# Will this change to a Trainium2 kernel pass its check?

The kernel runs 3 model parts in a row (falcon, hunyuan, whisper) on the 8 cores of one Trainium2 chip. It is written with Tile and Bass and kept as a source tree under src/, which a build step joins into one file. The check builds it, runs it in the instruction-level simulator with the race detector on, and compares the outputs with a reference. The source before the change passes.

## The change

~~~diff
--- a/src/common/arena.py
+++ b/src/common/arena.py
@@ -11,6 +11,7 @@
         return f"{name}_{self.serial}"
     def tile(self, name, shape, dtype, offset):
         assert offset + bytes_of(shape, dtype) <= END, (name, shape, offset)
+        print("TILE", self._name(name), shape, offset, bytes_of(shape, dtype))
         return self.sbuf.tile(list(shape), dtype, name=self._name(name), offset=offset)
     def bank(self, name, shape, dtype, bank):
         return self.psum.tile(list(shape), dtype, name=self._name(name), offset=BANK * bank)
--- a/src/common/layout.py
+++ b/src/common/layout.py
@@ -48,12 +48,13 @@
     xot=(1, 2), mxt=(3,), acc=(0, 1, 2),
     cacc=(0, 1), cs=(3, 4, 7, 3, 0, 1, 4, 7), css=(2,), ctp=(5,), cpv=(6,), m2t=(2,), coacc=(0, 1, 7),
     mean=(3,), var=(4,), gps=(5, 6, 5), bps=(7,), xps=(6, 7),
-    up=(0, 1, 2, 3, 4, 5), dn=(0, 1, 2, 3, 4, 5), sum=(0,),
+    up=(0, 1, 2, 3, 4, 5), dn=(0, 1, 2, 3, 4, 0, 1, 2, 3, 4, 0, 1, 2, 3, 4, 2, 3, 4),
 )
 WHISPER = dict(memT=R1, w_up=R0, w_down=R0 + 12800, w_coO=R0 + 25600, w_coC=R0 + 28160)
 WHISPER_EARLY = EARLY + [(R4 + 9280, R4 + 17856), (R1 + 25344, R3)]
-WHISPER_KEPT = [(R3, E2), (R1 + 15360, R1 + 16896), (R5, R5 + 11072), (R1 + 16896, R1 + 25344), (R0 + 29440, R5),
-                (R4, R4 + 9280), (R4 + 17856, R0), (R2, R2 + 16896), (R2 + 19712, R1)]
+WHISPER_BESIDE = [(R3, E2), (R1 + 15360, R1 + 16896), (R5, R5 + 11072), (R4 + 17856, R0), (R0 + 31744, R5)]
+WHISPER_BEHIND = [(R1 + 16896, R1 + 25344), (R0 + 29440, R0 + 31744), (R4, R4 + 9280), (R2, R2 + 16896), (R2 + 19712, R1)]
+WHISPER_KEPT = WHISPER_BESIDE + WHISPER_BEHIND
 WHISPER_BANKS = dict(
     lnA=(5,), hT=(7, 5), b_qkv=(2,), xres=(3,), qk=(6,), v=(7,),
     qkT=(5,), qkcT=(7,), s=(6, 5, 7), sPT=(6,), smix=(5,),
@@ -82,6 +83,9 @@
     ffn = _of(HUNYUAN, w_up=16896, part=8448, w_down=16896, gate=5632, hid=9216, t4=6336, xb=2112, u3=4608,
               recv=33792, cAll=16896, rall=3072, x2tok=2112)
     _apart("whisper's first weights beside hunyuan's ffn", ffn + HUNYUAN_KEPT + WHISPER_EARLY)
+    down = _of(HUNYUAN, part=8448, w_down=16896, hid=9216, t4=6336, recv=33792, x2tok=2112)
+    down += _of(WHISPER, memT=15360)
+    _apart("whisper's first stages beside hunyuan's down projection", down + HUNYUAN_KEPT + WHISPER_EARLY + WHISPER_BESIDE)
     late = _of(WHISPER, memT=15360, w_up=12800, w_down=12800, w_coO=2560, w_coC=1280)
     outg = (HUNYUAN["outg"], HUNYUAN["outg"] + 2816)
     _apart("whisper's x beside its own tiles", late + WHISPER_KEPT + WHISPER_EARLY + [outg])
--- a/src/hunyuan/ffn.py
+++ b/src/hunyuan/ffn.py
@@ -1,7 +1,8 @@
 from src.common.base import ALU, AXX, BF, ENG, F32, block
 from src.common.evacuate import ACT, copy, gelu, hi_lo
 from src.common.ordering import scoped
-from src.common.tensor import accumulate, chain
+from src.common.tensor import accumulate
+from src.common.topology import arms
 from src.hunyuan.config import D, HALF, HT, KT, NT, SL
 def alloc_ffn(k):
     k.hid = k.at("hid", [128, HT, NT, 128], BF)
@@ -38,7 +39,8 @@
     for kt in range(KT):
         for ht in range(HT):
             up_matmul(k, ups[ht], 0, ht, [kt])
-    meanwhile()
+        if kt in meanwhile:
+            meanwhile[kt]()
     for ht in range(HT):
         up_finish(k, ups[ht], 0, ht)
 @scoped
@@ -46,38 +48,45 @@
     up = k.bank("up", [128, 8, HALF], F32)
     up_matmul(k, up, 1, ht)
     up_finish(k, up, 1, ht)
-@scoped
-def down_matmul(k, tt):
-    nc = k.nc
-    part = k.part.next()
-    for c0, c1 in ((0, 512), (512, 1024), (1024, D)):
-        d = k.bank("dn", [128, 512], F32)
-        k.wdn.moving(nc, d[:, 0:c1 - c0], lambda ht: k.hid[:, ht, tt, :], slice(c0, c1))
-        copy(nc, ACT, part[:, c0:c1], d[:, 0:c1 - c0])
-    k.exchange.broadcast(k.recv[tt][:], part[:], alone=tt == NT - 1, rearrange="R p (S n) -> S p R n", sizes={"n": SL})
-@scoped
-def down_finish(k, tt, on_pe=False):
-    nc = k.nc
-    r, o = k.recv[tt], k.o.next()
-    if not on_pe:
-        t4 = k.t4.next()
-        nc.vector.tensor_tensor(t4[:], r[:, 0:4, :], r[:, 4:8, :], ALU.add)
-        nc.vector.tensor_tensor(t4[:, 0:2, :], t4[:, 0:2, :], t4[:, 2:4, :], ALU.add)
-        nc.vector.tensor_tensor(t4[:, 0, :], t4[:, 0, :], t4[:, 1, :], ALU.add)
-        total, t = t4[:, 0, :], t4[:, 1, :]
-    else:
-        ps, t = k.bank("sum", [128, SL], F32), k.t4.next()[:, 0, :]
-        chain(nc, ps[:], [(k.ident[:], r[:, i, :]) for i in range(8)])
-        total = ps[:]
-    nc.vector.tensor_tensor(t, total, k.gsl[:], ALU.mult)
-    nc.vector.tensor_tensor(o[:], t, k.x2tok[:, tt, :], ALU.add)
-    gather_rows(k, tt, o)
-def gather_rows(k, tt, o):
-    rows = k.outg[tt]
-    store = lambda: rows.store(k.nc.sync, k.out[block(tt), :])
-    if tt == 0:
-        rows.share(k.exchange, o[:])
-        store()
-    else:
-        rows.to_rank0(k.exchange, o[:], own=True, then=store, engines=(ENG.Pool, ENG.SP))
+class Down:
+    def __init__(self, k):
+        self.k, self.parts = k, {}
+        self.units = {f"D{tt}{c}": (lambda tt=tt, c=c: self.chunk(tt, c)) for tt in range(NT) for c in range(3)}
+    def chunk(self, tt, c):
+        k, nc = self.k, self.k.nc
+        if c == 0:
+            self.parts[tt] = k.part.next()
+        part, cols = self.parts[tt], slice(512 * c, min(512 * c + 512, D))
+        d = k.bank("dn", [128, 512], F32)[:, 0:cols.stop - cols.start]
+        k.wdn.moving(nc, d, lambda ht: k.hid[:, ht, tt, :], cols)
+        def out():
+            copy(nc, ACT, part[:, cols], d)
+            if cols.stop == D:
+                k.exchange.broadcast(k.recv[tt][:], part[:], rearrange="R p (S n) -> S p R n", sizes={"n": SL})
+        return out
+    def tile(self, tt):
+        with self.k.nc.named_scope(f"down_tile{tt}"):
+            for c in range(3):
+                self.chunk(tt, c)()
+    def finish(self, tt):
+        k, nc = self.k, self.k.nc
+        with nc.named_scope(f"down_finish{tt}"):
+            r, o, t4 = k.recv[tt], k.o.next(), k.t4.next()
+            nc.vector.tensor_tensor(t4[:], r[:, 0:4, :], r[:, 4:8, :], ALU.add)
+            nc.vector.tensor_tensor(t4[:, 0:2, :], t4[:, 0:2, :], t4[:, 2:4, :], ALU.add)
+            nc.vector.tensor_tensor(t4[:, 0, :], t4[:, 0, :], t4[:, 1, :], ALU.add)
+            nc.vector.tensor_tensor(t4[:, 1, :], t4[:, 0, :], k.gsl[:], ALU.mult)
+            nc.vector.tensor_tensor(o[:], t4[:, 1, :], k.x2tok[:, tt, :], ALU.add)
+            if tt == 0:
+                k.outg[tt].share(k.exchange, o[:])
+                k.outg[tt].store(nc.sync, k.out[block(tt), :])
+            else:
+                k.outg[tt].to_rank0(k.exchange, o[:], own=True)
+    def store(self, *tts):
+        k = self.k
+        with k.nc.named_scope("down_store"):
+            for _, rank in arms(k.tc, ENG.SP):
+                if rank == 0:
+                    for tt in tts:
+                        k.outg[tt].store(k.nc.sync, k.out[block(tt), :])
 
--- a/src/hunyuan/plan.py
+++ b/src/hunyuan/plan.py
@@ -10,7 +10,7 @@
     alloc_cross, co_part, cq_group, cq_norm, cross_scores, cross_turn, cross_values, plan_text, text_gain, text_kv,
     text_norm, text_share, text_turn, turn_mix2,
 )
-from src.hunyuan.ffn import alloc_ffn, down_finish, down_matmul, prepare_up, up_first, up_second
+from src.hunyuan.ffn import alloc_ffn, prepare_up, up_first, up_second
 from src.hunyuan.mod import mod_finish, mod_matvec, plan_wmod, silu_cond
 from src.hunyuan.norm2 import centre, deviation, gate_rows, own_gate, residual_rows, split_gate
 from src.hunyuan.oproj import load_own_rows, o_group, residual_base, square, turn_mix
@@ -150,7 +150,7 @@
     co_part(k, accs, 8, KT)
     mod_finish(k, k.m345[:, :, 2 * KT:3 * KT], k.modT[:, 3 * KT:4 * KT], k.vecT[:, 3 * KT:4 * KT])
     split_gate(k)
-def ffn(k, load_next):
+def ffn_up(k, load_next):
     nc = k.nc
     centre(k)
     for g in (0, 4, 8):
@@ -168,17 +168,11 @@
     prepare_up(k, 0, KT)
     own_gate(k)
     load_next()
-    up_first(k, lambda: residual_rows(k))
+    up_first(k, {4: lambda: residual_rows(k)})
+    for ht in range(HT):
+        up_second(k, ht)
+def down_tiles(k):
     k.recv = [k.at("recv", [128, 8, SL], BF, plus=2816 * i) for i in range(NT)]
     k.outg = [Rows(k.at("outg", [128, 8, SL], BF, plus=2816 * i)) for i in range(NT)]
-    k.exchange.open(Block([*k.recv, *k.outg], 12))
-    for ht in range(HT):
-        up_second(k, ht)
-    for tt in range(NT):
-        if tt >= 2:
-            down_finish(k, tt - 2)
-        down_matmul(k, tt)
-    warm_pe(k, 11, 7)
-    down_finish(k, 4)
-    down_finish(k, 5, on_pe=True)
+    return [*k.recv, *k.outg]
 
--- a/src/schedule.py
+++ b/src/schedule.py
@@ -1,7 +1,9 @@
+from src.common.exchange import Block
 from src.falcon import plan as falcon
 from src.falcon.context import Falcon
 from src.hunyuan import plan as hunyuan
 from src.hunyuan.context import Hunyuan
+from src.hunyuan.ffn import Down
 from src.whisper import plan as whisper
 from src.whisper.context import Whisper
 from src.whisper.loads import load_first as load_whisper
@@ -13,10 +15,13 @@
     hunyuan.to_self_attention(h)
     hunyuan.to_x1(h)
     hunyuan.to_x2(h)
-    hunyuan.ffn(h, load_next=lambda: load_whisper(w))
+    hunyuan.ffn_up(h, load_next=lambda: load_whisper(w))
+    tiles = [*hunyuan.down_tiles(h), *whisper.receive_tiles(w)]
+    program.exchange.open(Block(tiles, 12 + 20))
     whisper.take_rows(w, h.outg[0])
     whisper.start(w)
-    whisper.to_x1(w)
-    whisper.to_cross_mix(w)
+    down = Down(h)
+    whisper.to_x1(w, down)
+    whisper.to_cross_mix(w, down)
     whisper.to_output(w)
 
--- a/src/whisper/background.py
+++ b/src/whisper/background.py
@@ -5,7 +5,7 @@
 from src.whisper.config import HF, NF, NK
 from src.whisper.vectors import vector_units
 def background(k):
-    clash = lambda pending, name: pending[:1] == "T" and name[0] != "T" and pending[1] == name[1]
+    clash = lambda pending, name: pending[:1] == "T" and name[0] not in "TD" and pending[1] == name[1]
     return Background(k.stream, kv_units(k), clash, lambda: k.last)
 def kv_units(k):
     nc = k.nc
--- a/src/whisper/loads.py
+++ b/src/whisper/loads.py
@@ -22,10 +22,11 @@
     w_o = [Load(k.w_oO, [(k.w_oO[:, 0::2], wo[0:128]), (k.w_oO[:, 1::2], wo[192:320])])]
     w_o += [Load(k.w_oC, [(k.w_oC[:].rearrange("p q c -> p (q c)"), mid)])]
     w_qkv = [w.load(0) for w in k.w_qkv]
-    plan = [vectors(k), w_qkv, mem(0) + k.w_ck.loads(), mem(1, 2), w_o + mem(3)]
-    plan += [mem(4, 5) + k.w_cq.loads(), k.w_cv.loads()]
+    k.rest = [mem(3, 4), w_o + mem(5), k.w_cq.loads() + k.w_cv.loads()]
     k.first += [load.tile[:] for load in [*w_qkv, *k.w_ck.loads(), *k.w_cq.loads(), *k.w_cv.loads()]]
-    k.stream.section("whisper", plan)
+    k.stream.section("whisper", [vectors(k), w_qkv, mem(0) + k.w_ck.loads(), mem(1, 2)])
+def load_rest(k):
+    k.stream.section("whisper_rest", k.rest)
 def vectors(k):
     rows = [
         ("rowsA", D, ("g_a", "b_a")), ("rowsB", D, ("g_c", "b_c", "g_m", "b_m")),
--- a/src/whisper/plan.py
+++ b/src/whisper/plan.py
@@ -1,5 +1,4 @@
 from src.common.base import BF, F32, NC
-from src.common.exchange import Block
 from src.common.handover import Rows
 from src.whisper.background import background, swap_k, swap_v
 from src.whisper.config import CW, D, HF, NF, NK, T, TC
@@ -8,7 +7,7 @@
     co_projection, cross_mix, cross_norm, cross_out, cross_q, cross_q_tiles, cross_qc_tile, cross_scores,
     cross_softmax, cross_spread, cross_transpose, fold_cq, gather_cmix, spread_cq, swap_cq,
 )
-from src.whisper.loads import late_weights
+from src.whisper.loads import late_weights, load_rest
 from src.whisper.mlp import exchange_partials, final_residual, fold_up, gather_output, mlp, reduce_columns
 from src.whisper.project import o_projection, residual, residual_columns
 from src.whisper.self_attn import (
@@ -18,7 +17,7 @@
 from src.whisper.vectors import constants, feature_columns, late_constants, more_constants, qkv_bias, row_tables
 def take_rows(k, rows):
     k.x = rows.view(D, tokens=slice(0, T))
-def start(k):
+def receive_tiles(k):
     k.qkc_in = k.keep("qkc_in", [T, 2, 32], BF)
     k.cqc = k.keep("cqc", [T, 64], BF)
     k.MO = k.keep("MO", [128, NC, T], BF)
@@ -39,26 +38,36 @@
     shared = [
         k.qkc_in, k.cqc, k.MO, k.MC, k.X1, k.kx, k.kcr, k.vr, k.vo, k.CO, k.CM, k.X2, k.ST1, k.ST2, k.Y3, k.OUT,
     ]
+    k.first += [t[:] for t in shared if t is not k.OUT]
+    return shared
+def start(k):
     k.nc.scalar.preload_act_table_set("natural_log_exp_and_others")
     core_registers(k)
     constants(k)
-    k.exchange.open(Block(shared, 20))
-    k.first += [t[:] for t in shared if t is not k.OUT]
-def to_x1(k):
+def to_x1(k, down):
     k.bg = background(k)
+    k.bg.units.update(down.units)
     run, warm = k.bg.run, lambda n, bank=4: keep_warm(k, n, bank)
-    ln1_normalize(k)
+    down.tile(0)
+    down.tile(1)
     k.lnA, out = feature_columns(k, k.rowsA, "lnA", "lnA", F32)
     out()
-    warm(5)
+    qkv_bias(k)
+    down.finish(0)
+    load_rest(k)
+    down.tile(2)
+    down.finish(1)
+    more_constants(k)
+    down.tile(3)
+    ln1_normalize(k)
+    run("D40 D41")
     ln1_transpose(k)
-    warm(4)
-    qkv_bias(k)
+    run("D42")
     out = residual_columns(k)
     project_qkv(k, 0)
     project_qkv(k, 1)
     out()
-    more_constants(k)
+    down.finish(2)
     evacuate_qk(k)
     swap_c(k)
     project_qkv(k, 2)
@@ -67,36 +76,38 @@
     self_scores(k, 0)
     self_scores(k, 1)
     evacuate_v(k)
-    run("k_bias K00a K01a")
-    warm(2, 0)
+    run("k_bias K00a K01a D50")
     self_softmax(k, 0)
     self_softmax(k, 1)
     self_mix_transpose(k, (0, 1))
-    warm(1, 0)
     self_mix(k, (0, 1))
     gather_mixO(k)
-    run("K00b")
+    run("K00b D51")
     self_transposes_c(k)
     run("T10")
     self_scores(k, 2)
-    run("T11")
+    run("T11 D52")
     self_softmax(k, 2)
     run("K01b T20")
     self_mix_transpose(k, (2,))
-    warm(1)
     self_mix(k, (2,))
     gather_mixC(k)
     row_tables(k)
     late_constants(k)
     run("K10 K11 T21")
+    down.finish(3)
+    down.store(1, 2, 3)
     run("M0 own K20")
     k.res1 = residual(k, k.xb, 4, 0, "res1")
     o_projection(k, lambda: run("K21 T30"), lambda: run("T31"))
-def to_cross_mix(k):
+def to_cross_mix(k, down):
     bg, run, warm = k.bg, k.bg.run, lambda n, bank: keep_warm(k, n, bank)
     run("norms K30")
+    down.finish(4)
     run("T40 K31")
     fold_cq(k)
+    down.finish(5)
+    down.store(4, 5)
     bg.loads += late_weights(k)
     run("T41 M2")
     spread_cq(k)
~~~

## Review

The diff splits WHISPER_KEPT into WHISPER_BESIDE and WHISPER_BEHIND and changes the hunyuan bank lists dn and sum in src/common/layout.py. This look reads around those hunks: which offsets and banks do the hunyuan and whisper tables give, and what do the asserts over them compare?

~~~text
$ cat -n src/common/layout.py | sed -n '1,80p'
1	KB = 1024
2	END = 207 * KB + 512
3	SHARED = (209920, END)
4	FALCON = dict(
5	    w_up0=0, w_up1=16 * KB,
6	    x_late=0,
7	    h_in=16 * KB,
8	    w_o=32 * KB,
9	    mix_in=48 * KB,
10	    outbuf=32 * KB,
11	    own=76 * KB,
12	    h2=64 * KB,
13	    x2=80 * KB,
14	    mix_src=88 * KB,
15	    x=92 * KB, xn=100 * KB, h=108 * KB, w_qkv=124 * KB, v=148 * KB, ka=153 * KB, qa=161 * KB, pt=169 * KB,
16	    mix=181 * KB, junk=182 * KB,
17	    w_up2=92 * KB, w_up3=108 * KB, w_down1=124 * KB, w_down2=140 * KB, recv=156 * KB, part=168 * KB,
18	    rest=181 * KB,
19	)
20	FALCON_KEPT = [(189 * KB, SHARED[0])]
21	FALCON_BANKS = dict(acc=(0, 1), s0=(2,), s1=(3,), st=(4,), pv=(6, 7))
22	R4 = 0
23	R0 = R4 + 24640
24	R5 = R0 + 32768
25	E1 = R5 + 13824
26	R2 = E1 + 21440
27	R1 = R2 + 34144
28	R3 = R1 + 30976
29	E2 = R3 + 16896
30	E3 = E2 + 23904
31	HUNYUAN = dict(
32	    wmod01=R2, bm01r=R2 + 11264, wqkv=R2 + 16896, bqkvr=R2 + 28512, cond=R2 + 29568, hrows=R2 + 29920,
33	    hT=R2, xh=R3, wmod2=R3 + 11264,
34	    w_o=R1, w_cq=R0, w_co=R2, qT=R4, kT=R4 + 3072, V=R4 + 6144, pt=R4 + 8288, mix=R4 + 22112,
35	    memx=R5, memT=R5 + 4096, wckv=R5 + 8192,
36	    wmod345=R0, p=R4, cpt=R4 + 4096, mix2=R4 + 7168, mix2T=R4 + 9984, q2=R4 + 12096, x2b=R4 + 13632, csq=R4 + 15744,
37	    qc=R5, cT=R5 + 3072, x2rows=R5 + 5184, rall=R5 + 8000, x2tok=R5 + 11072, cAll=R3,
38	    w_up=R1, part=R1 + 16896, w_down=R0, gate=R0 + 16896, hid=R0 + 22528,
39	    t4=R4, o=R4 + 5632, xb=R4 + 7168, u3=R4 + 17856, recv=R2, outg=R2 + 16896,
40	)
41	EARLY = [(E1, R2), (E2, E3)]
42	HUNYUAN_KEPT = [(E3, SHARED[0])]
43	HUNYUAN_BANKS = dict(
44	    condT=(5,), modps=(6, 7, 3), b01ps=(5,), bqkvps=(6,), turnh=(7,), turnv=(6,),
45	    tp=(0, 1, 2), qk=(3, 4), vv=(5, 6), tq=(7,),
46	    se=(0, 1, 2, 3, 4, 5, 0, 1, 2, 0, 1, 5), s=(0, 1), st=(2, 4), row=(7,), pv=(6,),
47	    ttp=(0, 1), kv=(4, 5), tkn=(6,),
48	    xot=(1, 2), mxt=(3,), acc=(0, 1, 2),
49	    cacc=(0, 1), cs=(3, 4, 7, 3, 0, 1, 4, 7), css=(2,), ctp=(5,), cpv=(6,), m2t=(2,), coacc=(0, 1, 7),
50	    mean=(3,), var=(4,), gps=(5, 6, 5), bps=(7,), xps=(6, 7),
51	    up=(0, 1, 2, 3, 4, 5), dn=(0, 1, 2, 3, 4, 5), sum=(0,),
52	)
53	WHISPER = dict(memT=R1, w_up=R0, w_down=R0 + 12800, w_coO=R0 + 25600, w_coC=R0 + 28160)
54	WHISPER_EARLY = EARLY + [(R4 + 9280, R4 + 17856), (R1 + 25344, R3)]
55	WHISPER_KEPT = [(R3, E2), (R1 + 15360, R1 + 16896), (R5, R5 + 11072), (R1 + 16896, R1 + 25344), (R0 + 29440, R5),
56	                (R4, R4 + 9280), (R4 + 17856, R0), (R2, R2 + 16896), (R2 + 19712, R1)]
57	WHISPER_BANKS = dict(
58	    lnA=(5,), hT=(7, 5), b_qkv=(2,), xres=(3,), qk=(6,), v=(7,),
59	    qkT=(5,), qkcT=(7,), s=(6, 5, 7), sPT=(6,), smix=(5,),
60	    memT=(0, 1), kv=(2, 3, 4), kv_late=(6, 7),
61	    x=(5, 6), gram=(7,),
62	    cqrows=(0,), cqgb=(5,), cq=(7,), cqT=(7,), cqcT=(5,),
63	    cs=(0, 3), PT=(0, 3, 1, 4), norm=(0,), co=(2,), coc=(5,),
64	    upgb=(4,), x2t=(7,), up=(0, 1, 2, 3, 4), dn=(7, 5, 0), ln3=(6,), red=(4,),
65	)
66	def _apart(what, spans):
67	    spans = sorted(spans)
68	    for (_, end), (start, _) in zip(spans, spans[1:]):
69	        assert end <= start, (what, end, start)
70	def _of(places, **sizes):
71	    return [(places[key], places[key] + size) for key, size in sizes.items()]
72	def check():
73	    for kept in (FALCON_KEPT, HUNYUAN_KEPT + EARLY, WHISPER_KEPT + WHISPER_EARLY):
74	        _apart("spans of a layer", kept + [SHARED])
75	    down = _of(FALCON, w_up0=32 * KB, outbuf=32 * KB, h2=12 * KB, own=3 * KB, x2=8 * KB, w_down1=32 * KB,
76	               recv=24 * KB, rest=8 * KB)
77	    first = _of(HUNYUAN, wmod01=11264, bm01r=5632, wqkv=11616, bqkvr=1056, cond=352, hrows=192)
78	    _apart("hunyuan's first weights beside falcon's down phase", down + FALCON_KEPT + first)
79	    x = [(FALCON["outbuf"], FALCON["outbuf"] + 24 * KB)]
80	    norm = _of(HUNYUAN, hT=16896, xh=11264, wmod2=5632, w_o=30976, memx=13824, qT=8288)
~~~

Layout lines 54-56 list the early and kept spans of whisper, lines 43-52 and 57-65 give bank tuples per name, and lines 66-71 build static spans and assert that they do not overlap. The diff adds a print in src/common/arena.py beside these. How does the arena pick a span for a kept tile and a bank from a tuple?

~~~text
$ cat -n src/common/arena.py | sed -n '1,80p'
1	from src.common.base import bytes_of
2	from src.common.layout import END
3	BANK = 2048
4	class Arena:
5	    def __init__(self, tc, stack):
6	        self.sbuf = stack.enter_context(tc.sbuf_pool(name="arena", bufs=1))
7	        self.psum = stack.enter_context(tc.psum_pool(name="banks", bufs=1))
8	        self.serial = 0
9	    def _name(self, name):
10	        self.serial += 1
11	        return f"{name}_{self.serial}"
12	    def tile(self, name, shape, dtype, offset):
13	        assert offset + bytes_of(shape, dtype) <= END, (name, shape, offset)
14	        return self.sbuf.tile(list(shape), dtype, name=self._name(name), offset=offset)
15	    def bank(self, name, shape, dtype, bank):
16	        return self.psum.tile(list(shape), dtype, name=self._name(name), offset=BANK * bank)
17	class Frame:
18	    def __init__(self, arena, spans):
19	        self.arena, self.spans = arena, [list(span) for span in spans]
20	    def take(self, size):
21	        for span in self.spans:
22	            if span[0] + size <= span[1]:
23	                span[0] += size
24	                return span[0] - size
25	        raise MemoryError(f"{size} bytes, left: {self.spans}")
26	    def tile(self, name, shape, dtype):
27	        return self.arena.tile(name, shape, dtype, self.take(bytes_of(shape, dtype)))
28	class Ring:
29	    def __init__(self, arena, name, shape, dtype, offset=0, n=1, banks=None):
30	        self.arena, self.name, self.shape, self.dtype = arena, name, shape, dtype
31	        self.offset, self.banks, self.turn = offset, banks, 0
32	        self.n = n if banks is None else len(banks)
33	    def next(self):
34	        k, self.turn = self.turn % self.n, self.turn + 1
35	        if self.banks is not None:
36	            return self.arena.bank(self.name, self.shape, self.dtype, self.banks[k])
37	        return self.arena.tile(self.name, self.shape, self.dtype, self.offset + k * bytes_of(self.shape, self.dtype))
38	class Memory:
39	    def __init__(self, arena, places, kept, banks, **frames):
40	        self.arena, self.places, self.banks = arena, places, banks
41	        self.kept = Frame(arena, kept)
42	        self.frames = {name: Frame(arena, spans) for name, spans in frames.items()}
43	        self.taken = dict.fromkeys(banks, 0)
44	    def at(self, key, shape, dtype, name=None, plus=0):
45	        return self.arena.tile(name or key, shape, dtype, self.places[key] + plus)
46	    def keep(self, name, shape, dtype, frame=None):
47	        return self.frame(frame).tile(name, shape, dtype)
48	    def frame(self, name):
49	        return self.kept if name is None else self.frames[name]
50	    def ring(self, key, shape, dtype, n=1, frame=None):
51	        if key in self.banks:
52	            return Ring(self.arena, key, shape, dtype, banks=self.banks[key])
53	        if key in self.places:
54	            return Ring(self.arena, key, shape, dtype, self.places[key], n)
55	        return Ring(self.arena, key, shape, dtype, self.frame(frame).take(n * bytes_of(shape, dtype)), n)
56	    def bank(self, key, shape, dtype, at=None, name=None):
57	        if at is None:
58	            banks = self.banks[key]
59	            at = banks[self.taken[key] % len(banks)]
60	            self.taken[key] += 1
61	        return self.arena.bank(name or key, shape, dtype, at)
~~~

Arena lines 20-25 take the first span that fits, and lines 56-61 hand out banks by a per-name counter, with no check of who holds a bank. In src/whisper/plan.py the diff adds the D units to those of background, which src/whisper/background.py defines. Which banks do the K and T units take, and what do they leave as a pending copy?

~~~text
$ cat -n src/whisper/background.py | sed -n '1,75p'
1	from src.common.base import ALU, BF, F32, block
2	from src.common.evacuate import ACT, DVE, copy, shift
3	from src.common.planner import Background
4	from src.common.tensor import turn
5	from src.whisper.config import HF, NF, NK
6	from src.whisper.vectors import vector_units
7	def background(k):
8	    clash = lambda pending, name: pending[:1] == "T" and name[0] != "T" and pending[1] == name[1]
9	    return Background(k.stream, kv_units(k), clash, lambda: k.last)
10	def kv_units(k):
11	    nc = k.nc
12	    k.memT = k.at("memT", [128, NK, HF], BF)
13	    k.kn = k.keep("kn", [128, 2 * HF], BF)
14	    k.vn = k.keep("vn", [128, NF, 320], BF)
15	    k.b_ckf = k.keep("b_ckf", [128, 3])
16	    k.kv = "kv"
17	    def transpose(f, half):
18	        def unit():
19	            pt = k.bank("memT", [128, 5, 128], BF)
20	            k.last = turn(nc, [(pt[:, a, :], k.mem[f][:, 5 * half + a :: NK]) for a in range(5)], k.ident)
21	            dst = k.memT[:, 5 * half : 5 * half + 5, block(f)]
22	            return lambda: copy(nc, (DVE, ACT)[half], dst, pt[:])
23	        return unit
24	    def k_heads(f, n):
25	        cell = {}
26	        dst, bias = k.kn[:, block(NF * n + f)], k.b_ckf[:, n : n + 1]
27	        cols = slice(192 * n, 192 * n + 128)
28	        def multiply(half):
29	            of_mem = lambda a: k.memT[:, a, block(f)]
30	            k.last = k.w_ck.stationary(nc, cell["ps"][:], of_mem, cols, range(5 * half, 5 * half + 5))
31	        def first():
32	            cell["ps"] = k.bank(k.kv, [128, 128], F32)
33	            multiply(0)
34	        def second():
35	            multiply(1)
36	            ps = cell["ps"]
37	            return lambda: shift(nc, (DVE, ACT)[n], dst, ps[:], bias)
38	        def whole():
39	            first()
40	            return second()
41	        return first, second, whole
42	    def k_middle(f):
43	        def unit():
44	            ps = k.bank(k.kv, [128, 128], F32)
45	            for a in range(NK):
46	                for b in range(2):
47	                    nc.tensor.matmul(
48	                        ps[64 * b : 64 * b + 64, :], lhsT=k.w_ck.row(a)[:, 128:192], rhs=k.memT[:, a, block(f + b)],
49	                        start=a == 0, stop=a == NK - 1,
50	                    )
51	            def out():
52	                for b in range(2):
53	                    half = slice(64 * b, 64 * b + 64)
54	                    shift(nc, ACT, k.kco[0:64, block(f + b)], ps[half, :], k.b_ckf[half, 2:3])
55	            return out
56	        return unit
57	    def v_block(f):
58	        cell = {}
59	        def first():
60	            cell["ps"] = ps = k.bank(k.kv, [128, 320], F32)
61	            k.last = k.w_cv.moving(nc, ps[:], lambda a: k.memT[:, a, block(f)], ts=range(0, 5))
62	        def second():
63	            ps = cell["ps"]
64	            k.last = k.w_cv.moving(nc, ps[:], lambda a: k.memT[:, a, block(f)], ts=range(5, NK))
65	            return lambda: nc.vector.tensor_tensor(out=k.vn[:, f, :], in0=ps[:], in1=k.b_cvb[:], op=ALU.add)
66	        return [first, second]
67	    k_bias, norms, own, v_bias = vector_units(k)
68	    units = dict(k_bias=k_bias, norms=norms, own=own, v_bias=v_bias)
69	    for f in range(NF):
70	        v = v_block(f)
71	        for n in range(2):
72	            units[f"T{f}{n}"] = transpose(f, n)
73	            for part, unit in zip(("a", "b", ""), k_heads(f, n)):
74	                units[f"K{f}{n}{part}"] = unit
75	            units[f"V{f}{n}"] = v[n]
~~~

The diff changes the clash function that src/whisper/background.py passes to Background, a class imported from src/common/planner.py. This look asks where the class Background, the exchange, its broadcast and open, the Rows and the arms are defined.

~~~text
$ grep -rnE 'class |def (open|broadcast|arms|run|share|to_rank0|store|section|first|keep_warm|bank|scoped)\b' src
src/hunyuan/context.py:5:class Hunyuan(Context):
src/whisper/background.py:31:        def first():
src/whisper/background.py:59:        def first():
src/whisper/context.py:7:class Whisper(Context):
src/whisper/context.py:17:def keep_warm(k, n, bank):
src/schedule.py:8:def run(program):
src/common/evacuate.py:24:class Drain:
src/common/evacuate.py:31:    def run(self, name, reads, parts):
src/common/handover.py:3:class Rows:
src/common/handover.py:8:    def share(self, exchange, src, group=None):
src/common/handover.py:10:    def to_rank0(self, exchange, src, lanes=reaching, cut=slice(None), **how):
src/common/handover.py:14:    def store(self, queue, out, first=0, count=NC, cut=slice(None)):
src/common/arena.py:4:class Arena:
src/common/arena.py:15:    def bank(self, name, shape, dtype, bank):
src/common/arena.py:17:class Frame:
src/common/arena.py:28:class Ring:
src/common/arena.py:38:class Memory:
src/common/arena.py:56:    def bank(self, key, shape, dtype, at=None, name=None):
src/common/stream.py:4:class Load(NamedTuple):
src/common/stream.py:10:class Gate:
src/common/stream.py:13:class Stream:
src/common/stream.py:25:    def section(self, name, plan):
src/common/constants.py:4:class Constants:
src/common/vectors.py:4:class Stack:
src/common/weights.py:8:class Weight:
src/common/exchange.py:6:class Block(NamedTuple):
src/common/exchange.py:9:class Move(NamedTuple):
src/common/exchange.py:18:class Group:
src/common/exchange.py:24:class Exchange:
src/common/exchange.py:32:    def open(self, block):
src/common/exchange.py:52:    def broadcast(self, out, src, group=None, alone=False, **pattern):
src/common/exchange.py:99:    def to_rank0(self, place, src, lanes=reaching, group=None, own=False, then=None, engines=()):
src/common/context.py:10:class Program:
src/common/context.py:21:class Context:
src/common/norms.py:4:class RowStats:
src/common/topology.py:17:def arms(tc, *engines):
src/common/topology.py:26:class CoreIndex:
src/common/planner.py:9:class Op:
src/common/planner.py:17:class Later:
src/common/planner.py:20:    def open(self):
(53 lines in all)
~~~

Background lines 24-41 show that first takes a bank of kv at the a half and that its last read stands in the copy returned by the b half; T units use memT. The grep pointed to src/common/planner.py for the planning classes. When does Background emit a unit's matmuls and its returned copy?

~~~text
$ cat -n src/common/planner.py | sed -n '84,150p'
84	            if pending:
85	                waits[o] = len(pending)
86	            else:
87	                avail.append(o)
88	        self.ops = []
89	        while avail:
90	            o, eng, start = self._pick(avail)
91	            avail.remove(o)
92	            for tag in o.opens:
93	                turn = self.turn[tag]
94	                held[o, tag], self.slots[tag][turn] = turn, None
95	                self.turn[tag] = (turn + 1) % len(self.slots[tag])
96	            cost, emit = o.ways[eng]
97	            o.engine, o.end = eng, start + cost
98	            self.clock[eng] = o.end
99	            self.log.append((start, o.end, eng, o.name))
100	            o.last = emit()
101	            if o.pace:
102	                wait_for(self.tc, o.last, o.pace.last, "pacing")
103	            for opener, tag in o.closes:
104	                assert (opener, tag) in held, f"planner: {o.name} closes {opener.name}, which holds no bank"
105	                self.slots[tag][held.pop((opener, tag))] = o.end + SEM_US
106	            for u in users.get(o, ()):
107	                waits[u] -= 1
108	                if not waits[u]:
109	                    del waits[u]
110	                    avail.append(u)
111	        assert not waits, "planner: unreachable ops, such as " + next(iter(waits)).name
112	def in_order(words, jobs):
113	    for word in words.split():
114	        jobs[word[0]](*map(int, word[1:]))
115	class Background:
116	    def __init__(self, stream, units, clash, mark):
117	        self.stream, self.units, self.clash, self.mark = stream, units, clash, mark
118	        self.evacuate, self.pending = None, ""
119	        self.loads = []
120	    def run(self, names, load=True):
121	        for name in names.split():
122	            assert not self.clash(self.pending, name), (self.pending, name)
123	            after = self.units.pop(name)()
124	            self.settle()
125	            self.evacuate, self.pending = after, name
126	            if self.loads and load:
127	                self.stream.behind([self.loads.pop(0)], self.mark())
128	    def settle(self):
129	        if self.evacuate:
130	            self.evacuate()
131	        self.evacuate, self.pending = None, ""
~~~

Planner lines 120-131 emit a unit first and the copy of the unit before it afterwards, and the bank that K00a takes stays open at least until K00b. Plan hunks place D50, D51, D52 between K and T units. Which lines of src/whisper/plan.py, some hidden in the hunks, stand between, and where do T00, T01, K00b and K01b fall?

~~~text
$ cat -n src/whisper/plan.py | sed -n '18,95p'
18	from src.whisper.vectors import constants, feature_columns, late_constants, more_constants, qkv_bias, row_tables
19	def take_rows(k, rows):
20	    k.x = rows.view(D, tokens=slice(0, T))
21	def start(k):
22	    k.qkc_in = k.keep("qkc_in", [T, 2, 32], BF)
23	    k.cqc = k.keep("cqc", [T, 64], BF)
24	    k.MO = k.keep("MO", [128, NC, T], BF)
25	    k.MC = k.keep("MC", [128, 2, T], BF)
26	    k.X1 = k.keep("X1", [128, NK, T], BF)
27	    k.kx = k.keep("kx", [128, HF], BF)
28	    k.kco = k.keep("kco", [128, HF], BF)
29	    k.kcr = k.keep("kcr", [128, HF], BF)
30	    k.vr = k.keep("vr", [128, NF, 192], BF)
31	    k.vo = k.keep("vo", [128, NF, 128], BF)
32	    k.CO = k.keep("CO", [128, NC, T], BF)
33	    k.CM = k.keep("CM", [64, NC, TC], BF)
34	    k.X2 = k.keep("X2", [128, NK, T], BF)
35	    k.ST1 = k.keep("ST1", [T, NC, 2])
36	    k.ST2 = k.keep("ST2", [T, NC, 2])
37	    k.Y3 = k.keep("Y3", [128, NK * T], BF)
38	    k.OUT = Rows(k.keep("OUT", [T, NC, CW], BF))
39	    shared = [
40	        k.qkc_in, k.cqc, k.MO, k.MC, k.X1, k.kx, k.kcr, k.vr, k.vo, k.CO, k.CM, k.X2, k.ST1, k.ST2, k.Y3, k.OUT,
41	    ]
42	    k.nc.scalar.preload_act_table_set("natural_log_exp_and_others")
43	    core_registers(k)
44	    constants(k)
45	    k.exchange.open(Block(shared, 20))
46	    k.first += [t[:] for t in shared if t is not k.OUT]
47	def to_x1(k):
48	    k.bg = background(k)
49	    run, warm = k.bg.run, lambda n, bank=4: keep_warm(k, n, bank)
50	    ln1_normalize(k)
51	    k.lnA, out = feature_columns(k, k.rowsA, "lnA", "lnA", F32)
52	    out()
53	    warm(5)
54	    ln1_transpose(k)
55	    warm(4)
56	    qkv_bias(k)
57	    out = residual_columns(k)
58	    project_qkv(k, 0)
59	    project_qkv(k, 1)
60	    out()
61	    more_constants(k)
62	    evacuate_qk(k)
63	    swap_c(k)
64	    project_qkv(k, 2)
65	    self_transposes(k)
66	    run("T00 T01")
67	    self_scores(k, 0)
68	    self_scores(k, 1)
69	    evacuate_v(k)
70	    run("k_bias K00a K01a")
71	    warm(2, 0)
72	    self_softmax(k, 0)
73	    self_softmax(k, 1)
74	    self_mix_transpose(k, (0, 1))
75	    warm(1, 0)
76	    self_mix(k, (0, 1))
77	    gather_mixO(k)
78	    run("K00b")
79	    self_transposes_c(k)
80	    run("T10")
81	    self_scores(k, 2)
82	    run("T11")
83	    self_softmax(k, 2)
84	    run("K01b T20")
85	    self_mix_transpose(k, (2,))
86	    warm(1)
87	    self_mix(k, (2,))
88	    gather_mixC(k)
89	    row_tables(k)
90	    late_constants(k)
91	    run("K10 K11 T21")
92	    run("M0 own K20")
93	    k.res1 = residual(k, k.xb, 4, 0, "res1")
94	    o_projection(k, lambda: run("K21 T30"), lambda: run("T31"))
95	def to_cross_mix(k):
~~~

Plan line 70 with the diff gives k_bias K00a K01a D50 in one run, K00b follows at line 78 and K01b at line 84, so K00 and K01 stay open across D50. Does any line outside background.py take a kv bank earlier, reset the counter or set the banks by hand?

~~~text
$ grep -rnE 'k\.kv\b|"kv|kv=|\.taken|"dn"|k_bias|at=[^=]|\.bank\(k\.|def bank' src
src/hunyuan/cross.py:30:    kv = k.bank("kv", [128, 2, SL], F32)
src/hunyuan/cross.py:47:    k.exchange.broadcast(k.Kall[0:E], k.kc[0:E], repeat="R p h k -> S p R h k")
src/hunyuan/cross.py:48:    k.exchange.broadcast(k.Vall[:], k.vc[:], repeat="R p t h e -> S p R t h e")
src/hunyuan/plan.py:47:    k.exchange.broadcast(m01[:], part01[:], repeat="R p t -> S p R t")
src/hunyuan/plan.py:66:        k.exchange.broadcast(k.m2[:], part2[:], repeat="R p t -> S p R t")
src/hunyuan/plan.py:146:    k.exchange.broadcast(k.m345[:], part345[:], repeat="R p t -> S p R t")
src/hunyuan/plan.py:159:        k.exchange.broadcast(k.cAll[0][:, :, k0:k1, :], k.cT[:, 0, k0:k1, :], repeat="R p m t -> S p R m t")
src/hunyuan/plan.py:161:    k.exchange.broadcast(k.rall[:], k.rstd[:], repeat="R p t -> S p R t")
src/hunyuan/plan.py:162:    k.exchange.broadcast(k.cAll[1][:], k.cT[:, 1, :, :], repeat="R p m t -> S p R m t")
src/hunyuan/ffn.py:54:        d = k.bank("dn", [128, 512], F32)
src/whisper/cross_attn.py:145:    k.exchange.broadcast(k.CO[:], k.cmixO[:], "local", repeat="R p t -> S p R t")
src/whisper/cross_attn.py:146:    k.exchange.broadcast(k.CM[:], k.cmixC[:], "local", repeat="R p t -> S p R t")
src/whisper/mlp.py:27:    dn = [k.bank("dn", [128, n, T], F32) for n in (5, 3, 2)]
src/whisper/project.py:63:    k.exchange.broadcast(ST[:], st[:], "local", repeat="R t c -> S t R c")
src/whisper/project.py:72:        repeat="R (s a) f -> S (R s) a f", sizes=dict(s=16, a=5),
src/whisper/plan.py:70:    run("k_bias K00a K01a")
src/whisper/plan.py:112:    k.kv = "kv_late"
src/whisper/vectors.py:72:    def k_bias():
src/whisper/vectors.py:73:        ps = k.bank(k.kv, [128, 3], F32)
src/whisper/vectors.py:80:        k.lnB, out = feature_columns(k, k.rowsB, "lnB", k.kv, BF)
src/whisper/vectors.py:83:        ps = k.bank(k.kv, [80, 2, 7], F32)
src/whisper/vectors.py:92:        ps = k.bank(k.kv, [128, 320], F32)
src/whisper/vectors.py:96:    return k_bias, norms, own, v_bias
src/whisper/self_attn.py:110:    k.exchange.broadcast(k.MO[:], k.mixO[:], "local", repeat="R p t -> S p R t")
src/whisper/self_attn.py:112:    k.exchange.broadcast(k.MC[:], k.mixC[:], "local", repeat="R (s q) t -> S (R s) q t", sizes=dict(s=16, q=2))
src/whisper/background.py:16:    k.kv = "kv"
src/whisper/background.py:32:            cell["ps"] = k.bank(k.kv, [128, 128], F32)
src/whisper/background.py:44:            ps = k.bank(k.kv, [128, 128], F32)
src/whisper/background.py:60:            cell["ps"] = ps = k.bank(k.kv, [128, 320], F32)
src/whisper/background.py:67:    k_bias, norms, own, v_bias = vector_units(k)
src/whisper/background.py:68:    units = dict(k_bias=k_bias, norms=norms, own=own, v_bias=v_bias)
src/whisper/context.py:21:        o_at=lambda r: 32 * (r % 2), c_at=lambda r: 128 - 128 * (r % 2), col0=lambda r: CW * r,
src/whisper/context.py:22:        k_at=lambda r: HF * (r % 2), t_at=lambda r: TC * (r % 2),
src/common/handover.py:9:        exchange.broadcast(self.tile[:], src, group, repeat="R p f -> S p R f")
src/common/arena.py:15:    def bank(self, name, shape, dtype, bank):
src/common/arena.py:43:        self.taken = dict.fromkeys(banks, 0)
src/common/arena.py:56:    def bank(self, key, shape, dtype, at=None, name=None):
src/common/arena.py:59:            at = banks[self.taken[key] % len(banks)]
src/common/arena.py:60:            self.taken[key] += 1
src/common/layout.py:15:    x=92 * KB, xn=100 * KB, h=108 * KB, w_qkv=124 * KB, v=148 * KB, ka=153 * KB, qa=161 * KB, pt=169 * KB,
(48 lines in all)
~~~

Vectors line 73 makes k_bias take kv bank 2, so K00a gets 3 and K01a 4, while the diff gives D50, D51, D52 banks 2, 3, 4: D51 meets K00 before its copy and D52 meets K01 before K01b. What does Tile do when a tile takes memory of one still in use?

~~~text
$ grep -rnE 'overlap|deadlock|released|cycle of|still live|stale|already (been )?(freed|released)' docs
(library or docs, not printed)
~~~

Line 167 of docs/SKILL.md mentions pool tiles at a given offset and line 36 of docs/trainium-docs/programming-models/02-tile.md mentions pool reuse, but the matches did not show what happens while an old tile is in use. Which lines of 02-tile.md describe tiles placed by offset, their waits and their release?

~~~text
$ grep -rnE 'offset=|offset.*(tile|wait|overlap)|[Dd]eadlock|live together|release|manual_schedule' docs/trainium-docs/programming-models/02-tile.md
(library or docs, not printed)
~~~

Line 48 of 02-tile.md showed that, for tiles placed with offset=, the first write of a tile waits for the last use of the tiles written earlier on the same bytes. Line 206 showed that in a manual_schedule region the compile stops as deadlocked where an instruction waits for a pool slot that nothing but a later instruction of its own engine frees. Does src/ fix the issue order of PE, and over which region?

~~~text
$ grep -rnE 'manual_schedule|issue_after|PE\b|hunyuan\.|whisper\.run|schedule\.run|tile_critical|priority' src
src/main.py:4:from src.hunyuan.config import input_shard_spec as spec_hunyuan
src/hunyuan/cross.py:9:from src.hunyuan.config import D, D_TXT, E, H, HALF, KT, M_TXT, OWN, SL
src/hunyuan/cross.py:10:from src.hunyuan.qkv import by_head, rms_heads
src/hunyuan/norm2.py:7:from src.hunyuan.config import D, HALF, KT, OWN, SL
src/hunyuan/plan.py:6:from src.hunyuan.attention import alloc_attention, early_max, self_attention
src/hunyuan/plan.py:7:from src.hunyuan.config import D, E, H, HALF, HID, HT, KT, M_TXT, NT, OWN, SL
src/hunyuan/plan.py:8:from src.hunyuan.context import warm_pe
src/hunyuan/plan.py:9:from src.hunyuan.cross import (
src/hunyuan/plan.py:13:from src.hunyuan.ffn import alloc_ffn, down_finish, down_matmul, prepare_up, up_first, up_second
src/hunyuan/plan.py:14:from src.hunyuan.mod import mod_finish, mod_matvec, plan_wmod, silu_cond
src/hunyuan/plan.py:15:from src.hunyuan.norm2 import centre, deviation, gate_rows, own_gate, residual_rows, split_gate
src/hunyuan/plan.py:16:from src.hunyuan.oproj import load_own_rows, o_group, residual_base, square, turn_mix
src/hunyuan/plan.py:17:from src.hunyuan.qkv import (
src/hunyuan/plan.py:20:from src.hunyuan.vectors import (
src/hunyuan/vectors.py:6:from src.hunyuan.config import D, E, KT, SCALE, SL
src/hunyuan/mod.py:6:from src.hunyuan.config import SL
src/hunyuan/attention.py:7:from src.hunyuan.config import E, NT, SL, T
src/hunyuan/ffn.py:5:from src.hunyuan.config import D, HALF, HT, KT, NT, SL
src/hunyuan/context.py:4:from src.hunyuan.config import EPS
src/hunyuan/qkv.py:7:from src.hunyuan.attention import early_max
src/hunyuan/qkv.py:8:from src.hunyuan.config import D, E, KT, NT, SL, T
src/hunyuan/oproj.py:8:from src.hunyuan.config import D, HALF, KT, NT, OWN
src/whisper/context.py:24:    for name, value in by_arms(k.tc, k.nc, k.nc.tensor, ENG.PE, values).items():
src/schedule.py:4:from src.hunyuan.context import Hunyuan
src/schedule.py:11:    falcon.down_and_out(f, guests=[("hunyuan", 3.0, lambda: hunyuan.load_first(h))])
src/schedule.py:12:    hunyuan.take_rows(h, f.outbuf, f.out)
src/schedule.py:13:    hunyuan.to_self_attention(h)
src/schedule.py:14:    hunyuan.to_x1(h)
src/schedule.py:15:    hunyuan.to_x2(h)
src/schedule.py:16:    hunyuan.ffn(h, load_next=lambda: load_whisper(w))
src/common/evacuate.py:37:        with self.tc.tile_critical(name=name, done=done):
src/common/stream.py:31:        with nc.named_scope("load_" + name), self.tc.tile_critical(name="load_" + name, done=done):
src/common/context.py:16:        stack.enter_context(tc.manual_schedule())
~~~

The grep over src/ showed manual_schedule() without engines in src/common/context.py line 16, so the written order holds on each engine, PE included. The diff now opens one Block of hunyuan and whisper tiles through program.exchange. What does open in src/common/exchange.py do with its tiles and count, and does broadcast accept the changed arguments?

~~~text
$ cat -n src/common/exchange.py | sed -n '1,80p'
1	from concourse import bass
2	from contextlib import ExitStack
3	from typing import NamedTuple, Sequence
4	from src.common.base import CHIP, NC
5	from src.common.topology import address_of, arms, mask_of, reaching
6	class Block(NamedTuple):
7	    tiles: list
8	    slots: int
9	class Move(NamedTuple):
10	    lanes: Sequence
11	    pieces: list
12	    @staticmethod
13	    def of(lanes, src, to):
14	        return Move(lanes, [(src, to)])
15	def arrivals(plan, rank):
16	    moves = [move for sender in range(NC) for move in plan(sender)]
17	    return sum(len(m.lanes) for m in moves if any(to == rank for _, dsts in m.pieces for to, _ in dsts))
18	class Group:
19	    def __init__(self, slot):
20	        self.slot, self.due, self.sources = slot, dict.fromkeys(range(NC), 0), {r: [] for r in range(NC)}
21	    def sent(self, rank, count, aps):
22	        self.due[rank] += count
23	        self.sources[rank] += aps
24	class Exchange:
25	    def __init__(self, tc, stack):
26	        self.tc, self.nc = tc, tc.nc
27	        self.cc = self.block = None
28	        stack.push(self._leave)
29	    def _leave(self, failed, *_):
30	        if failed is None:
31	            self.close()
32	    def open(self, block):
33	        self.close()
34	        self.block = ExitStack()
35	        opened = self.tc.collective(replica_groups=CHIP, sems=block.slots, shared_outs=[t[:] for t in block.tiles])
36	        self.cc = self.block.enter_context(opened)
37	        self.slots, self.groups = list(self.cc.sems), {}
38	    def close(self):
39	        if self.block is not None:
40	            for name in self.groups:
41	                self.settle(name)
42	            self.block.close()
43	        self.block = None
44	    def slot(self):
45	        return self.slots.pop(0)
46	    def _group(self, name):
47	        if name is None:
48	            return None, {}
49	        if name not in self.groups:
50	            self.groups[name] = Group(self.slot())
51	        return self.groups[name], dict(local_sem=self.groups[name].slot)
52	    def broadcast(self, out, src, group=None, alone=False, **pattern):
53	        slot = self.slot()
54	        group, local = self._group(group)
55	        count = self.cc.remote_dma_broadcast_einops(out, src, remote_sem=slot, **pattern, **local)
56	        for rank in range(NC) if group else ():
57	            group.sent(rank, self.nc.gpsimd.remote_dma_broadcast_local_sem_inc, [src])
58	        self.cc.wait_inc(slot, count, acquire=[out], block_collective=alone)
59	    def send(self, slot, plan, group=None, then=None, engines=()):
60	        group, local = self._group(group)
61	        seen = set()
62	        for arm, rank in arms(self.tc, *engines):
63	            taken, moves, sources = 0, [], []
64	            for lanes, pieces in plan(rank):
65	                mask = mask_of(lanes)
66	                assert not mask & taken, (rank, lanes)
67	                taken |= mask
68	                aimed = []
69	                for src, dsts in pieces:
70	                    to = [(dst, address_of(arm, core, lanes)) for core, dst in dsts]
71	                    aimed.append(([src], [bass.Dst(dst, rid=pa.rid, pnc=pa.pnc, write_sem=slot.sem) for dst, pa in to]))
72	                    sources.append(src)
73	                if len(aimed) == 1:
74	                    moves.append(bass.RemoteDMATransfer(dma_engine_mask=mask, srcs=aimed[0][0], dsts=aimed[0][1]))
75	                else:
76	                    how = dict(pieces=aimed, alu_op=bass.HOSTGEN_ALU_COPY)
77	                    moves.append(bass.RemoteDMATransfer(dma_engine_mask=mask, **how))
78	            if moves:
79	                self.cc.remote_dma_fused(moves, **local)
80	            if rank not in seen and group:
~~~

Exchange lines 32-37 pass the joined list as shared_outs with 32 sems, and line 52 accepts a call without alone; to_rank0 was not in the printed lines. The grep showed manual_schedule at line 16 of src/common/context.py. Does it enclose the whole run, is program.exchange defined there, and does k.bank lead to the Memory counter?

~~~text
$ cat -n src/common/context.py | sed -n '1,50p'
1	from src.common.arena import Arena
2	from src.common.base import F32, P
3	from src.common.constants import Constants
4	from src.common.evacuate import Drain
5	from src.common.exchange import Exchange
6	from src.common.layout import check
7	from src.common.stream import Stream
8	from src.common.tensor import warm
9	from src.common.topology import CoreIndex
10	class Program:
11	    def __init__(self, tc, ins, outs, stack):
12	        self.tc, self.nc, self.ins, self.outs = tc, tc.nc, ins, outs
13	        check()
14	        self.arena = Arena(tc, stack)
15	        self.stream = Stream(tc)
16	        stack.enter_context(tc.manual_schedule())
17	        self.exchange = Exchange(tc, stack)
18	        self.consts = Constants(tc.nc, self.arena)
19	        self.drain = Drain(tc)
20	        self.core = CoreIndex()
21	class Context:
22	    def __init__(self, program, name, out, memory):
23	        self.tc, self.nc, self.out = program.tc, program.nc, program.outs[out]
24	        self.arena, self.stream, self.exchange = program.arena, program.stream, program.exchange
25	        self.consts, self.core, self.ident = program.consts, program.core, program.consts.ident
26	        self.drain = program.drain
27	        self.ins = {k[len(name) + 1 :]: v for k, v in program.ins.items() if k.startswith(name + "_")}
28	        self.memory, self.rings = memory, {}
29	        self.at, self.bank = memory.at, memory.bank
30	    def keep(self, name, shape, dtype=F32, frame=None):
31	        return self.memory.keep(name, shape, dtype, frame)
32	    def ring(self, key, shape, dtype, n=1, frame=None):
33	        return self.memory.ring(key, shape, dtype, n, frame)
34	    def warm(self, n, bank, operand):
35	        warm(self.nc, n, [self.bank("warm", [P, 512], F32, at=bank)[:]], operand)
36	    def next(self, key, shape, dtype, n):
37	        if key not in self.rings:
38	            self.rings[key] = self.ring(key, shape, dtype, n)
39	        return self.rings[key].next()
~~~

Context lines 16, 17 and 29 answer all three: the written order is entered for the whole program, program.exchange exists at line 17, and k.bank is Memory.bank. That settles the bank hazard: D52 takes bank 4 from K01 before K01b. Still open are the spill of kept tiles into BEHIND, the limit on 32 sems, and the rank-0 stores. Does the build refuse the kernel with a cycle?

## Verdict

1. The change interleaves hunyuan's down chunks (D units) with whisper's start, sharing PSUM banks and SBUF. Before, down_matmul and down_finish were written before whisper.to_x1, so no dn tile was written between K01a and K01b.
2. Banks of kv: layout.py:60 gives (2, 3, 4). k_bias takes 2 (vectors.py:73), K00a takes 3 and K01a takes 4 (background.py:32).
3. Banks of dn: fifteen chunks, D00 to D42, come first, so the last three entries give D50 bank 2, D51 bank 3, D52 bank 4 (arena.py:56-61).
4. D50: k_bias is settled when K00a runs (planner.py:123-125), so bank 2 comes free.
5. D51: K00b's matmuls precede it on PE, and its copy of bank 3 is written afterwards. D51 must wait for that copy, which likely can run.
6. D52, the heaviest risk: it is written after T11, while K01b follows in "K01b T20". K01b still multiplies into K01a's bank 4 and its copy reads it. By 02-tile.md:48, D52's first write waits for that last use. context.py:16 fixes the written order on every engine, so on PE K01b stands behind D52. The copy that ends the use of bank 4 needs K01b's matmuls, so neither can go first. For a pool slot that nothing but a later instruction of the same engine frees, 02-tile.md:206 says that the compile stops.
7. The static spans of lines 86-88 in the changed layout do not overlap. Still open: kept tiles spilling into WHISPER_BEHIND, a limit on the 32 sems, and the rank-0 stores. They weigh less than step 6.

Forecast: deadlock.

## The check

~~~text
tile_stack_falcon_hunyuan_whisper.py: 50 modules, 3420 lines
E   concourse.bass_interp.DeadlockException: Deadlock detected!
E   Tile dn_1308_18319 (needed by I-18320, InstMatmult from src/common/tensor.py:3) is waiting for a slot of tag 'offset=8192 bytes=2048 bufs=1 align_bytes=32' of pool 'banks' (bufs=1); all of that tag's slots are held by kv_1291_18246.
E   If the tiles on a line above must be live at the same time, raise bufs= for their tag or give some of them another tag.
E   If tiles on the same bytes must be live at the same time, give one of them other bytes, for example with offset= or a larger ring window.
Core 0 deadlocked waiting for tile slot dn_1308_18319 (space=PSUM, bytes=262144, tag=Some("offset=8192 bytes=2048 bufs=1 align_bytes=32_banks_98")) in I-18320
(cores stuck: [0]; every core's waits and its program are in check.log)
1 failed
~~~

## Finding the cause

The run answered that the build stops: a dn tile at offset 8192, which is bank 4 of 2048 bytes, waits for a slot held by kv_1291. This look asks which other dn and kv tiles check.log names around that point, so that the pair can be matched to D and K units.

~~~text
$ grep -rnE '(dn|kv)_1[0-9]{3}|memT_1[0-9]{3}' check.log
22366:Core 0 deadlocked waiting for tile slot dn_1308_18319 (space=PSUM, bytes=262144, tag=Some("offset=8192 bytes=2048 bufs=1 align_bytes=32_banks_98")) in instruction I-18320
35218:I-15524:  SP DMACopy no_sync_deps=[I-15523] out=[sym_ap(b_qkv_1085_15507)] in=[sym_ap(whisper_b_q)] queue=qSPDynamicHW mode=Copy oob_is_err=True cce_op=AluOpType.bypass single_packet=False ant_dge_precooked=False  update:S[stream19]+=16 layer=timed_kernel/load_whisper
35219:I-15525:  SP DMACopy no_sync_deps=[I-15524] out=[sym_ap(b_qkv_1085_15507)] in=[sym_ap(whisper_b_k)] queue=qSPDynamicHW mode=Copy oob_is_err=True cce_op=AluOpType.bypass single_packet=False ant_dge_precooked=False  update:S[stream19]+=16 layer=timed_kernel/load_whisper
35220:I-15526:  SP DMACopy no_sync_deps=[I-15525] out=[sym_ap(b_qkv_1085_15507)] in=[sym_ap(whisper_b_v)] queue=qSPDynamicHW mode=Copy oob_is_err=True cce_op=AluOpType.bypass single_packet=False ant_dge_precooked=False  update:S[stream19]+=16 layer=timed_kernel/load_whisper
42666:I-22375:  PE Matmult out=[sym_ap(dn_1479_22241)] in=[sym_ap(hid_1487_22246), sym_ap(w_down_1380_19653)] start_tensor_calc=False stop_tensor_calc=True tile_size=(128, 128) tile_position=(0, 0)  layer=timed_kernel
42667:I-22376:  PE Matmult no_sync_deps=[I-22375] out=[sym_ap(dn_1479_22241)] in=[sym_ap(hid_1487_22246), sym_ap(w_down_1380_19653)] start_tensor_calc=False stop_tensor_calc=True tile_size=(128, 128) tile_position=(0, 0)  layer=timed_kernel
42668:I-22377:  PE Matmult no_sync_deps=[I-22376] out=[sym_ap(dn_1479_22241)] in=[sym_ap(hid_1487_22246), sym_ap(w_down_1380_19653)] start_tensor_calc=False stop_tensor_calc=True tile_size=(128, 128) tile_position=(0, 0)  layer=timed_kernel
42669:I-22378:  PE Matmult no_sync_deps=[I-22377] out=[sym_ap(dn_1479_22241)] in=[sym_ap(hid_1487_22246), sym_ap(w_down_1380_19653)] start_tensor_calc=False stop_tensor_calc=True tile_size=(128, 128) tile_position=(0, 0)  layer=timed_kernel
42670:I-22379:  PE Matmult no_sync_deps=[I-22378] out=[sym_ap(dn_1479_22241)] in=[sym_ap(hid_1487_22246), sym_ap(w_down_1380_19653)] start_tensor_calc=False stop_tensor_calc=True tile_size=(128, 128) tile_position=(0, 0)  update:S[drain_pe]++1 layer=timed_kernel
42671:I-22380:  PE Matmult no_sync_deps=[I-22379] out=[sym_ap(dn_1480_22242)] in=[sym_ap(hid_1487_22246), sym_ap(w_down_1380_19653)] start_tensor_calc=False stop_tensor_calc=True tile_size=(128, 128) tile_position=(0, 0)  layer=timed_kernel
42672:I-22381:  PE Matmult no_sync_deps=[I-22380] out=[sym_ap(dn_1480_22242)] in=[sym_ap(hid_1487_22246), sym_ap(w_down_1380_19653)] start_tensor_calc=False stop_tensor_calc=True tile_size=(128, 128) tile_position=(0, 0)  layer=timed_kernel
42673:I-22382:  PE Matmult no_sync_deps=[I-22381] out=[sym_ap(dn_1480_22242)] in=[sym_ap(hid_1487_22246), sym_ap(w_down_1380_19653)] start_tensor_calc=False stop_tensor_calc=True tile_size=(128, 128) tile_position=(0, 0)  update:S[drain_pe]++1 layer=timed_kernel
[cut]
~~~

The message names dn and kv_1291 at bank 4. For a replacement bank the other users between K00b and K01b matter, so this look asks which lines of src/whisper, self_attn.py among them, take a bank.

~~~text
$ grep -rnE '^def |bank\(|feature_columns|keep_warm' src/whisper
src/whisper/cross_attn.py:8:def fold_cq(k):
src/whisper/cross_attn.py:10:    rows = k.bank("cqrows", [2, CW], F32)
src/whisper/cross_attn.py:20:def spread_cq(k):
src/whisper/cross_attn.py:22:    ps = k.bank("cqgb", [T, 2, CW], F32)
src/whisper/cross_attn.py:27:def cross_q(k):
src/whisper/cross_attn.py:29:    ps = k.bank("cq", [T, CW], F32)
src/whisper/cross_attn.py:40:def swap_cq(k):
src/whisper/cross_attn.py:45:def cross_q_tiles(k):
src/whisper/cross_attn.py:47:    pt = k.bank("cqT", [128, T], BF)
src/whisper/cross_attn.py:55:def cross_qc_tile(k):
src/whisper/cross_attn.py:57:    ptc = k.bank("cqcT", [64, TC], F32)
src/whisper/cross_attn.py:62:def cross_scores(k, j):
src/whisper/cross_attn.py:69:    s = k.bank("cs", [120, 3, 512], F32)
src/whisper/cross_attn.py:80:def cross_softmax(k, j):
src/whisper/cross_attn.py:90:def cross_transpose(k, j, g):
src/whisper/cross_attn.py:92:    pp = k.bank("PT", [128, 6, 120], BF)
src/whisper/cross_attn.py:102:def cross_norm(k, j):
src/whisper/cross_attn.py:115:def cross_spread(k):
src/whisper/cross_attn.py:117:    so = k.bank("norm", [128, T + TC], F32)
src/whisper/cross_attn.py:122:def cross_mix(k, tiles, last=False):
src/whisper/cross_attn.py:126:        k.oT = k.bank("co", [128, T], F32)
src/whisper/cross_attn.py:127:        k.oC = k.bank("coc", [64, TC], F32)
src/whisper/cross_attn.py:138:def cross_out(k):
src/whisper/cross_attn.py:144:def gather_cmix(k):
src/whisper/cross_attn.py:147:def co_projection(k, meanwhile):
src/whisper/config.py:13:def input_shard_spec():
src/whisper/mlp.py:8:def fold_up(k, ms):
src/whisper/mlp.py:11:        k.upgb_ps = k.bank("upgb", [128, NM, 2], F32)
src/whisper/mlp.py:18:def final_residual(k):
src/whisper/mlp.py:20:    pt = k.bank("x2t", [T, 2, 80], F32)
src/whisper/mlp.py:24:def mlp(k):
src/whisper/mlp.py:26:    ups = [k.bank("up", [128, T], F32) for m in range(NM)]
src/whisper/mlp.py:27:    dn = [k.bank("dn", [128, n, T], F32) for n in (5, 3, 2)]
src/whisper/mlp.py:41:        bc_ps.append(k.bank("ln3", [128, T], F32))
src/whisper/mlp.py:81:def down(k, dn):
src/whisper/mlp.py:96:def exchange_partials(k):
src/whisper/mlp.py:99:def reduce_columns(k):
src/whisper/mlp.py:101:    ps = k.bank("red", [T, CW], F32)
src/whisper/mlp.py:106:def settle_exit(k):
src/whisper/mlp.py:109:def gather_output(k):
(119 lines in all)
~~~

The log shows dn_1308 at offset 8192, bank 4, needed on PE, held by kv_1291; the self_attn matches were cut off by the line limit, but layout lines 57-59 give the self-attention names between D50 and K01b banks 5, 6, 7. This patch asks whether moving D51 off K00's bank and D52 off K01's bank removes the cycle.

The message names dn_1308 in bank 4 (8192 = 4 * 2048), whose slot kv_1291 holds. k_bias, K00a and K01a take kv banks 2, 3 and 4. The changed dn tuple in src/common/layout.py ends in 2, 3, 4, so D52 takes bank 4 after T11, while K01's second half, K01b, is written only in "K01b T20". manual_schedule() keeps the written order on PE: D52's first matmul waits for the release of K01's tile, and the matmuls that lead to that release stand behind it. D51 in bank 3 also takes K00's bank before its copy is written. Bank 2 is free for D51, because K00b settles D50, and bank 3 is free for D52, because D51 settles K00b.

~~~diff
--- a/src/common/layout.py
+++ b/src/common/layout.py
@@ -48,7 +48,7 @@
     xot=(1, 2), mxt=(3,), acc=(0, 1, 2),
     cacc=(0, 1), cs=(3, 4, 7, 3, 0, 1, 4, 7), css=(2,), ctp=(5,), cpv=(6,), m2t=(2,), coacc=(0, 1, 7),
     mean=(3,), var=(4,), gps=(5, 6, 5), bps=(7,), xps=(6, 7),
-    up=(0, 1, 2, 3, 4, 5), dn=(0, 1, 2, 3, 4, 0, 1, 2, 3, 4, 0, 1, 2, 3, 4, 2, 3, 4),
+    up=(0, 1, 2, 3, 4, 5), dn=(0, 1, 2, 3, 4, 0, 1, 2, 3, 4, 0, 1, 2, 3, 4, 2, 2, 3),
 )
 WHISPER = dict(memT=R1, w_up=R0, w_down=R0 + 12800, w_coO=R0 + 25600, w_coC=R0 + 28160)
 WHISPER_EARLY = EARLY + [(R4 + 9280, R4 + 17856), (R1 + 25344, R3)]
~~~

The wait of D52 on K01's bank should be gone, and the build should pass the point where it stopped. The check likely passes. The remaining doubt lies in parts not read, such as the rank-0 stores and the placement of the kept tiles.

~~~text
tile_stack_falcon_hunyuan_whisper.py: 50 modules, 3420 lines
Relative error of output 0 in the simulator: 4.741e-03
Relative error of output 1 in the simulator: 5.486e-03
Relative error of output 2 in the simulator: 7.072e-03
1 passed
~~~

## Why

In src/common/layout.py the changed dn tuple ends in 2, 3, 4, so chunk D52 takes PSUM bank 4. K01a takes kv bank 4 too, and K01b, which still multiplies into that tile, is written after D52. By 02-tile.md, the first write of a tile placed with offset= waits for the last use of tiles written earlier on its bytes. Inside the manual_schedule() region K01b stands behind D52 on PE, so that last use cannot come first. The build stopped with dn_1308 at offset 8192 waiting for kv_1291. With 2, 2, 3 the check passed; that patch also moved D51 off K00's bank 3, which the runs do not isolate.

The failing order put a dn chunk on K01's bank between K01a and K01b; the source before the change and the version that passed put none there.

Read before the verdict: src/common/layout.py:1-80, src/common/arena.py:1-80, src/whisper/background.py:1-75, src/common/planner.py:84-150, src/whisper/plan.py:18-95, src/common/exchange.py:1-80, src/common/context.py:1-50.
